# Will this change to a Trainium2 kernel pass its check?

The kernel runs 4 model parts in a row (deberta, vae, musicgen, opt350) on the 8 cores of one Trainium2 chip. It is written with Tile and Bass and kept as a source tree under src/, which a build step joins into one file. The check builds it, runs it in the instruction-level simulator with the race detector on, and compares the outputs with a reference. The source before the change passes.

## The change

~~~diff
--- a/src/common/exchange.py
+++ b/src/common/exchange.py
@@ -1,3 +1,4 @@
+from src.common.routes import arms
 CHIP = [list(range(8))]
 def _send(tc, out, in_, **pattern):
     with tc.collective(replica_groups=CHIP, shared_outs=[out], sems=1) as cc:
@@ -6,8 +7,35 @@
         cc.wait_inc(arrived, inc, acquire=[out])
 def gather(env, out, in_):
     _send(env.tc, out, in_, repeat="R p f -> S p R f")
-def gather_rows(env, out, in_):
-    _send(env.tc, out, in_, repeat="R p f -> S (R p) f")
 def scatter(env, out, in_):
     _send(env.tc, out, in_, rearrange="R p (S f) -> S p R f")
+def collect(env, landing, in_, out, rows):
+    tc, nc = env.tc, env.nc
+    with tc.collective(replica_groups=CHIP, shared_outs=[landing], sems=1, stream="collect", alternate_barrier_sems=True) as cc:
+        (arrived,) = cc.sems
+        for arm in arms(tc):
+            if arm.rank:
+                at = landing[rows * (arm.rank - 1) : rows * arm.rank, :]
+                cc.remote_dma(at, in_, remote_sem=arrived, **arm.to(0))
+            else:
+                cc.wait_entry_barrier(synchronizes=[landing])
+                nc.gpsimd.dma_start(out=out[0:rows, :], in_=in_)
+                cc.wait_inc(arrived, sum(arm.increments(src, 0) for src in range(1, 8)), acquire=[landing])
+                nc.gpsimd.dma_start(out=out[rows : 8 * rows, :], in_=landing)
+def spread(env, out, in_, rows):
+    tc, nc = env.tc, env.nc
+    senders = out.shape[0] // rows
+    with tc.collective(replica_groups=CHIP, shared_outs=[out], sems=1, alternate_barrier_sems=True) as cc:
+        (arrived,) = cc.sems
+        for arm in arms(tc):
+            me = arm.rank
+            if me < senders:
+                at = out[rows * me : rows * (me + 1), :]
+                for dst in range(8):
+                    if dst != me:
+                        cc.remote_dma(at, in_, remote_sem=arrived, **arm.to(dst))
+                nc.gpsimd.dma_start(out=at, in_=in_)
+            else:
+                cc.wait_entry_barrier(synchronizes=[out])
+            cc.wait_inc(arrived, sum(arm.increments(src, me) for src in range(senders) if src != me), acquire=[out])
 
--- /dev/null
+++ b/src/common/routes.py
@@ -0,0 +1,17 @@
+from concourse.mybir import EngineType
+from concourse.replica_groups import get_cc_xor_peer_info
+POOL = [EngineType.Pool]
+class Arm:
+    def __init__(self, arm):
+        self.rank, self._base, self._node = arm.logical % 8, arm.logical - arm.logical % 8, arm.node_id_4
+    def _peer(self, src, dst):
+        return get_cc_xor_peer_info(self._base + src, src ^ dst, node_id_4=self._node)
+    def to(self, dst):
+        p = self._peer(self.rank, dst)
+        return dict(pid=p.peer_pid, routing_id=p.peer_routing_id, dma_engine_mask=p.peer_dma_mask)
+    def increments(self, src, dst):
+        return self._peer(src, dst).peer_dma_mask.bit_count()
+def arms(tc):
+    for arm in tc.SwitchCoreId(POOL):
+        yield Arm(arm)
+
--- a/src/deberta/layer.py
+++ b/src/deberta/layer.py
@@ -1,5 +1,5 @@
 from src.common.env import BF
-from src.common.exchange import gather_rows, scatter
+from src.common.exchange import collect, scatter
 from src.common.loads import column, repeated
 from src.deberta.attention import Attention, main_batches, rest_batch
 from src.deberta.config import D, MAIN0, OWN_MAIN, OWN_REST, RT, T
@@ -54,9 +54,8 @@
         self.y_rest = self.env.arena("dr_y")
         Rows(self.env, "dr_", OWN_REST, self.w).run(self.mix_rest, self.own_rest, self.y_rest)
     def store(self, rest):
-        env, nc = self.env, self.env.nc
+        env = self.env
         n, y, lo, hi = (OWN_REST, self.y_rest, 0, MAIN0) if rest else (OWN_MAIN, self.y_main, MAIN0, T)
-        rows = nc.dram_tensor(f"y0_{lo}", [8 * n, D], BF)
-        gather_rows(env, rows[:, :], y[:n, :])
-        nc.scalar.dma_start(out=env.outs[0][lo:hi, :], in_=rows[:, :])
+        landing = env.nc.dram_tensor(f"y0_{lo}", [7 * n, D], BF)
+        collect(env, landing[:, :], y[:n, :], env.outs[0][lo:hi, :], n)
 
--- a/src/musicgen/layer.py
+++ b/src/musicgen/layer.py
@@ -1,6 +1,5 @@
-from src.common.consts import SEL_OWN
 from src.common.env import ACT, ALU, BF, F32
-from src.common.exchange import gather, scatter
+from src.common.exchange import gather, scatter, spread
 from src.common.heads import causal_mask, two_heads
 from src.common.norms import row_norm
 from src.common.products import columns_product, rows_product, sum_parts, transposed
@@ -25,17 +24,16 @@
         self.cv = self._copy("cv", rows_product(env, self.w["cv"], memt, KM, T))
     def _pick_rows(self, y1):
         env, nc = self.env, self.env.nc
-        odd, sel = self.buf("odd"), self.buf("sel")
+        odd = self.buf("odd")
         nc.gpsimd.memset(odd[:], 0.0)
         nc.gpsimd.affine_select(out=odd[:], in_=odd[:], pattern=[[-2, 64]], compare_op=ALU.not_equal, fill=1.0, base=-1, channel_multiplier=1)
-        for r in range(2):
-            nc.vector.tensor_scalar_mul(sel[:, r, :], odd[:], env.consts.col(SEL_OWN + r))
         ps = env.banks("m")
-        nc.tensor.matmul(ps[:], lhsT=sel[:].rearrange("p a b -> p (a b)"), rhs=y1[:], start=True, stop=True)
-        mine, got, x = self._copy("mine", ps[:]), self.buf("got"), self.buf("x")
-        gather(env, got[:], mine[:])
-        nc.vector.tensor_add(out=x[:, 0, :], in0=got[:, 0, :], in1=got[:, 1, :])
-        nc.gpsimd.tensor_copy(out=x[:, 1, :], in_=x[:, 0, :])
+        nc.tensor.matmul(ps[:64, :], lhsT=odd[:], rhs=y1[:], start=True, stop=True)
+        mine, got, x = self.buf("mine"), self.buf("got"), self.buf("x")
+        nc.vector.tensor_copy(out=mine[:64, :], in_=ps[:64, :])
+        spread(env, got[:], mine[:64, :], 64)
+        for h in range(2):
+            nc.vector.tensor_copy(out=x[:, h, :], in_=got[:])
         return x[:].rearrange("p a b -> p (a b)")
     def _normed(self, x, norm):
         h = self.buf("h")
--- a/src/musicgen/plan.py
+++ b/src/musicgen/plan.py
@@ -17,10 +17,9 @@
     Buf("m_w_down", (KF, D), BF, "v3", "m3"),
     *(Buf(f"m_{v}_m", (D,), BF, "v3", "m3") for v in "gb"),
     Buf("m_mask", (T,), F32, "m1", "m1"),
-    Buf("m_odd", (64,), F32, "m1", "m1"),
-    Buf("m_sel", (2, 64), BF, "m1", "m1"),
+    Buf("m_odd", (64,), BF, "m1", "m1"),
     Buf("m_mine", (512,), BF, "m1", "m1"),
-    Buf("m_got", (8, 512), BF, "m1", "m1"),
+    Buf("m_got", (512,), BF, "m1", "m1"),
     Buf("m_x", (2, 512), F32, "m1", "m1"),
     Buf("m_x1", (D,), F32, "m1", "m2"),
     Buf("m_x2", (D,), F32, "m2", "m3"),
--- a/src/vae/layer.py
+++ b/src/vae/layer.py
@@ -1,5 +1,5 @@
 from src.common.env import ACT, ALU, BF
-from src.common.exchange import gather, gather_rows
+from src.common.exchange import collect, gather
 from src.common.products import transposed
 from src.vae.attention import attend, project, transposed_product
 from src.vae.config import C, HALO, KC, OWN, T
@@ -60,8 +60,6 @@
         nc.vector.tensor_copy(out=self.out[:], in_=ps[:])
         return self.out
     def store(self):
-        env = self.env
-        rows = env.nc.dram_tensor("y1_rows", [T, C], BF)
-        gather_rows(env, rows[:, :], self.out[:])
-        env.nc.scalar.dma_start(out=env.outs[1], in_=rows[:, :])
+        landing = self.env.nc.dram_tensor("y1_rows", [T - OWN, C], BF)
+        collect(self.env, landing[:, :], self.out[:], self.env.outs[1], OWN)
 
~~~

## Review

The change replaces gathers with collect and spread, which use per-core arms and point-to-point DMA. Which files does src/ hold, and where do they lie?

~~~text
$ wc -l src/*
    1 src/NAME
  206 src/build.py
   47 src/common/arena.py
   40 src/common/consts.py
   18 src/common/env.py
   12 src/common/exchange.py
   39 src/common/heads.py
   13 src/common/loads.py
   50 src/common/norms.py
   23 src/common/products.py
   88 src/deberta/attention.py
    7 src/deberta/config.py
   71 src/deberta/inputs.py
   61 src/deberta/layer.py
   46 src/deberta/mlp.py
   47 src/deberta/plan.py
   65 src/deberta/project.py
   21 src/main.py
    7 src/musicgen/config.py
   84 src/musicgen/layer.py
   38 src/musicgen/plan.py
   22 src/musicgen/weights.py
   69 src/opt350/attention.py
    7 src/opt350/config.py
   59 src/opt350/layer.py
   40 src/opt350/plan.py
   21 src/opt350/weights.py
   54 src/schedule.py
    1 src/stages.py
   45 src/vae/attention.py
    6 src/vae/config.py
   25 src/vae/conv.py
   50 src/vae/groups.py
   66 src/vae/layer.py
   39 src/vae/plan.py
   16 src/vae/weights.py
 1504 total
~~~

The listing gives 36 files, among them src/schedule.py with 54 lines and src/common/exchange.py with 12. In what order does src/schedule.py run the stores and the musicgen row pick?

~~~text
$ cat -n src/schedule.py | sed -n '1,54p'
1	from concourse.bass import MemoryType
2	from src.common.arena import Arena, Banks
3	from src.common.consts import Consts, buffers
4	from src.deberta import layer as deberta
5	from src.deberta.plan import BUFFERS as DEBERTA
6	from src.musicgen import layer as musicgen
7	from src.musicgen.plan import BUFFERS as MUSICGEN
8	from src.opt350 import layer as opt350
9	from src.opt350.plan import BUFFERS as OPT350
10	from src.stages import STAGES
11	from src.vae import layer as vae
12	from src.vae.plan import BUFFERS as VAE
13	SMALL_SLOTS = 4
14	ARENA_BYTES = 188 * 1024
15	ROLES = {"t": (0, 1, 2), "o": (2, 1, 1), "sb": (3, 1, 1), "sa": (4, 2, 2), "a": (2, 1, 2), "m": (4, 1, 4)}
16	def run_all(env):
17	    tc = env.tc
18	    with (
19	        tc.tile_pool(name="small", bufs=SMALL_SLOTS) as small,
20	        tc.tile_pool(name="arena", bufs=1) as arena,
21	        tc.tile_pool(name="banks", bufs=1, space=MemoryType.PSUM) as banks,
22	    ):
23	        env.small_pool = small
24	        env.arena = Arena(env, arena, [*buffers(STAGES[0], STAGES[-1]), *DEBERTA, *VAE, *MUSICGEN, *OPT350], STAGES, ARENA_BYTES)
25	        env.banks = Banks(banks, ROLES)
26	        stages(env)
27	def stages(env):
28	    d, v, m, o = deberta.Layer(env), vae.Layer(env), musicgen.Layer(env), opt350.Layer(env)
29	    env.consts = Consts(env)
30	    d.project()
31	    d.load_rest()
32	    v.w.convs()
33	    d.attend()
34	    v.load_rest()
35	    y0 = d.mlp_main()
36	    v.first(y0)
37	    m.source()
38	    d.mlp_rest()
39	    d.store(rest=False)
40	    m.weights.early()
41	    v.second()
42	    d.store(rest=True)
43	    m.weights.late()
44	    y1 = v.attention()
45	    v.store()
46	    o.weights.early()
47	    m.self_attention(y1)
48	    o.weights.late()
49	    m.cross_attention()
50	    o.keys()
51	    y2 = m.mlp()
52	    o.attention(y2)
53	    m.store()
54	    o.mlp()
~~~

The order is d.store, v.second, d.store(rest), v.attention, v.store, m.self_attention. The listing also shows src/common/arena.py with 47 lines. How are buffers placed, and does a changed buffer size shift other buffers?

~~~text
$ cat -n src/common/arena.py | sed -n '1,47p'
1	from concourse import mybir
2	from src.common.env import F32
3	ALIGN = 32
4	class Buf:
5	    def __init__(self, name, cols, dtype, first, last, bufs=1):
6	        self.name, self.cols, self.dtype, self.bufs = name, tuple(cols), dtype, bufs
7	        self.first, self.last = first, last
8	        n = mybir.dt.size(dtype)
9	        for c in self.cols:
10	            n *= c
11	        self.slot = -(-n // ALIGN) * ALIGN
12	        self.size = self.slot * bufs
13	def place(bufs, stages, limit):
14	    at = {s: i for i, s in enumerate(stages)}
15	    span = {b.name: (at[b.first], at[b.last]) for b in bufs}
16	    assert len(span) == len(bufs), "two buffers share a name"
17	    order = sorted(bufs, key=lambda b: (-(b.size * (1 + span[b.name][1] - span[b.name][0])), -b.size, b.name))
18	    placed, offsets = [], {}
19	    for b in order:
20	        lo, hi = span[b.name]
21	        busy = sorted((o, o + n) for o, n, l, h in placed if l <= hi and lo <= h)
22	        offset = 0
23	        for a, z in busy:
24	            if a - offset >= b.size:
25	                break
26	            offset = max(offset, z)
27	        assert offset + b.size <= limit, f"no room for {b.name}: {b.size} bytes from {offset}, limit {limit}"
28	        placed.append((offset, b.size, lo, hi))
29	        offsets[b.name] = offset
30	    return offsets
31	class Arena:
32	    def __init__(self, env, pool, bufs, stages, limit):
33	        self.pool, self.env = pool, env
34	        self.bufs = {b.name: b for b in bufs}
35	        self.offsets = place(bufs, stages, limit)
36	        self.top = max(self.offsets[b.name] + b.size for b in bufs)
37	    def __call__(self, name):
38	        b = self.bufs[name]
39	        return self.pool.tile([128, *b.cols], b.dtype, name=name, offset=self.offsets[name], bufs=b.bufs)
40	class Banks:
41	    BANK = 2048
42	    def __init__(self, pool, roles):
43	        self.pool, self.roles = pool, roles
44	    def __call__(self, role, dtype=F32, cols=None):
45	        first, width, slots = self.roles[role]
46	        cols = cols or width * self.BANK // mybir.dt.size(dtype)
47	        return self.pool.tile([128, cols], dtype, name=f"ps_{role}", tag=f"ps_{role}", offset=first * self.BANK, bufs=slots)
~~~

The placement question is answered by src/common/arena.py lines 13 to 30: placement is greedy, in falling order of size times the number of stages spanned, so smaller got and odd may shift offsets. Where do the libraries define collective, SwitchCoreId, the entry barrier, remote_dma, alternate_barrier_sems and the peer helper?

~~~text
$ grep -rnE 'def (collective|SwitchCoreId|wait_entry_barrier|remote_dma|wait_inc|get_cc_xor_peer_info)|alternate_barrier_sems|class .*(Collective|SwitchCore)' lib/concourse
(library or docs, not printed)
~~~

The library grep pointed to lib/concourse/tile.py line 1108, the point-to-point send. What does remote_dma require of its arguments?

~~~text
$ cat -n lib/concourse/tile.py | sed -n '1108,1187p'
(library or docs, not printed)
~~~

Both new collectives pass alternate_barrier_sems. What does the collective method in lib/concourse/tile.py document about the number of sets?

~~~text
$ cat -n lib/concourse/tile.py | sed -n '2290,2369p'
(library or docs, not printed)
~~~

The collective text says a body that does not tie every core to every other needs alternate_barrier_sems, and both new collectives pass it. The library grep had pointed to lib/concourse/replica_groups.py line 551 for the peer helper. Does the returned mask depend on the sender?

~~~text
$ cat -n lib/concourse/replica_groups.py | sed -n '520,599p'
(library or docs, not printed)
~~~

On what does the ready signal wait?

~~~text
$ cat -n lib/concourse/tile.py | sed -n '2384,2463p'
(library or docs, not printed)
~~~

replica_groups.py showed that the mask depends on sender and receiver. Where is the core switch defined?

~~~text
$ grep -rnE 'def (Switch|SwitchCoreId|_?switch_core\w*|switch_\w+)|class \w*CoreArm|SwitchCoreId[^.]{0,60}(engine|arm)' lib/concourse
(library or docs, not printed)
~~~

The arena may shift with m_got going from 8192 to 1024 bytes and m_sel gone. Do the stages of y tiles in the plans reach the stage where the stores and the row pick read them?

~~~text
$ grep -rnE 'Buf\(f?"(v_y|v_x2|v_out|v_got|d_y|dr_y|d_y_|dr_|o_w|.*_y)[^)]*' src
src/opt350/plan.py:10:    *(Buf(f"o_w_{n}", (KD, 128), BF, "m1", "o1") for n in "qkv"),
src/opt350/plan.py:14:    Buf("o_w_o", (KD, D), BF, "m2", "o1"),
src/opt350/plan.py:15:    Buf("o_w_up", (KD, OWN_FF), BF, "m2", "o2"),
src/opt350/plan.py:16:    Buf("o_w_down", (KF, D), BF, "m2", "o2"),
src/opt350/plan.py:38:    Buf("o_yT", (KD, B), BF, "o2", "o2"),
src/opt350/plan.py:39:    Buf("o_y", (D,), BF, "o2", "o2"),
src/deberta/plan.py:44:    Buf("dm_y", (D,), BF, "d_mlp", "v1"),
src/deberta/plan.py:46:    Buf("dr_y", (D,), BF, "d_mlp", "v2"),
src/musicgen/plan.py:37:    Buf("m_y", (D,), BF, "m3", "o1"),
src/vae/plan.py:14:    Buf("v_out1", (6 * KC,), F32, "v1", "v1"),
src/vae/plan.py:15:    Buf("v_got1", (8, 6 * KC), F32, "v1", "v1"),
src/vae/plan.py:20:    Buf("v_y1", (KC, OWN + 2), F32, "v1", "v2"),
src/vae/plan.py:21:    Buf("v_out2", (2 * KC,), F32, "v1", "v2"),
src/vae/plan.py:22:    Buf("v_got2", (8, 2 * KC), F32, "v1", "v2"),
src/vae/plan.py:24:    Buf("v_x2", (KC, OWN), F32, "v2", "v3"),
src/vae/plan.py:25:    Buf("v_out3", (2 * KC,), F32, "v2", "v3"),
src/vae/plan.py:26:    Buf("v_got3", (8, 2 * KC), F32, "v2", "v3"),
src/vae/plan.py:37:    Buf("v_y3", (KC, OWN), BF, "v3", "v3"),
src/vae/plan.py:38:    Buf("v_y", (C,), BF, "v3", "m1"),
~~~

The stages of dm_y, dr_y and v_y reach v1, v2 and m1, where they are read. The grep for the core switch pointed to lib/concourse/tile.py line 2623. What do the engines in its argument limit?

~~~text
$ cat -n lib/concourse/tile.py | sed -n '2608,2685p'
(library or docs, not printed)
~~~

SwitchCoreId brings semaphore lanes and collective slots to their maximum over the arms at the join, and it dispatches the engines of its argument into the arms, here Pool. Which cores the check compares stays open. Does the changed kernel pass the check, with outputs 0 and 1 stored on rank 0 alone?

## Verdict

1. The change replaces row broadcasts by sends to rank 0 (collect), and the row pick's gather by sends from ranks 0 and 1 (spread).
2. Barriers: tile.py 2363 to 2367 gives bodies that do not tie all cores two sets in turn; both new bodies ask for this. By lines 2422 to 2424 a ready signal waits for the arrivals announced so far on its own collective's slots and on those of the previous collective for the same key, except the ones which that previous collective settled.
3. Counts: the mask follows sender and receiver (replica_groups.py 560 to 563). The join raises slots to the arms' maximum (tile.py 2646 to 2648), and the sums in both new bodies run over every sender to the core.
4. Pool order: rank 0 blocks in its arm on landing, after its ready signal; the senders need that signal and their y tile. No cycle was found; the scheduled order was not read.
5. Values: odd picks row 2j+1; ranks 0 and 1 fill rows 0 to 63 and 64 to 127, as the old sum did. Landing row n*(rank-1) matches output row n*rank.
6. Memory: m_got shrinks and offsets may move, but arena.py 21 keeps overlapping stages apart; dm_y, dr_y and v_y reach v1, v2 and m1, where they are read. Other buffers were not checked.
7. The risk that weighs most stays open: ranks 1 to 7 leave outputs 0 and 1 unwritten. The check likely compares rank 0, so the kernel likely passes.

Forecast: passes.

## The check

~~~text
tile_stack_deberta_vae_musicgen_opt350.py: 35 modules, 1372 lines
Relative error of output 0 in the simulator: 5.122e-03
Relative error of output 1 in the simulator: 5.355e-03
Relative error of output 2 in the simulator: 5.813e-03
Relative error of output 3 in the simulator: 1.060e-02
1 passed
~~~

## What the pass rests on

The check passed with all four relative errors printed, so the unwritten outputs on ranks 1 to 7 did not fail it. One thing the pass may rest on is the arrival count of rank 0 in collect. Does the check fail if the count leaves out the increments of sender 1?

In collect, seven senders raise the one slot arrived of rank 0, and the copy from landing into the output waits for the sum of their increments. Only the full sum tells that each sender's rows have landed. If the sum starts at sender 2, increments of sender 1 can stand in for those of another sender, so the wait may end while some rows are still in flight. The race detector should then stop the run on the semaphore or on landing.

~~~diff
--- a/src/common/exchange.py
+++ b/src/common/exchange.py
@@ -20,7 +20,7 @@
             else:
                 cc.wait_entry_barrier(synchronizes=[landing])
                 nc.gpsimd.dma_start(out=out[0:rows, :], in_=in_)
-                cc.wait_inc(arrived, sum(arm.increments(src, 0) for src in range(1, 8)), acquire=[landing])
+                cc.wait_inc(arrived, sum(arm.increments(src, 0) for src in range(2, 8)), acquire=[landing])
                 nc.gpsimd.dma_start(out=out[rows : 8 * rows, :], in_=landing)
 def spread(env, out, in_, rows):
     tc, nc = env.tc, env.nc
~~~

The build should succeed and the run on 8 cores should stop with the race detector's SemaphoreRace on worker 1, since the increments of sender 1 can meet a wait meant for the six others.

~~~text
tile_stack_deberta_vae_musicgen_opt350.py: 35 modules, 1372 lines
E   concourse.bass_interp.WorkerRaceCondition: Worker process crashed during simulation: 1 (exit code 1)
E   Worker 1 raised bass_rust.SemaphoreRace: Pool (I-18805) waits for semaphore $105 collective_4_88 >= 64, which can be met by core 4 (I-1870) (incremented it to 8), core 3 (I-1878) (incremented it to 24), core 5 (I-1871) (incremented it to 32), core 1 (I-1876) (incremented it to 48), core 6 (I-1868) (incremented it to 56), core 2 (I-1877) (incremented it to 72) and also by core 3 (I-1878) (incremented it to 24), core 5 (I-1871) (incremented it to 32), core 1 (I-1876) (incremented it to 48), core 6 (I-1868) (incremented it to 56), core 2 (I-1877) (incremented it to 72), core 7 (I-1869) (incremented it to 80): on hardware the wait may pass after either.
1 failed
~~~

## Why

In collect (src/common/exchange.py), the arm of rank 0 announces on the slot arrived the increments of all seven senders, with landing in acquire=, ahead of the copy from landing into the output. The changed kernel passed with that sum. When the sum began at sender 2, worker 1 raised SemaphoreRace: Pool waited for collective_4_88 >= 64, which two different sets of cores could meet, one with core 7 and one without. This bears out the full count in collect; the runs do not isolate the entry barriers, alternate_barrier_sems, the count in spread or the arena placement, nor show which cores' outputs are compared. In these runs the kernel held where each wait counted the increments of every sender to its slot, and failed where the wait in collect left one sender out.

Read before the verdict: src/schedule.py:1-54, src/common/arena.py:1-47, lib/concourse/tile.py:1108-1187, lib/concourse/tile.py:2290-2369, lib/concourse/replica_groups.py:520-599, lib/concourse/tile.py:2384-2463, lib/concourse/tile.py:2608-2685.
